# Will this change to a Trainium2 kernel pass its check?

The kernel runs 4 model parts in a row (eva02, gmlpl, whispd, pythia410) on the 8 cores of one Trainium2 chip. It is written with Tile and Bass and kept as a source tree under src/, which a build step joins into one file. The check builds it, runs it in the instruction-level simulator with the race detector on, and compares the outputs with a reference. The source before the change passes.

## The change

~~~diff
--- a/src/eva02/own.py
+++ b/src/eva02/own.py
@@ -33,24 +33,31 @@
     t = s.pool(env.nc.gpsimd.tensor_tensor(out=w.xo[:], in0=w.x1[:], in1=high(w.x1), op=Alu.subtract))
     s.keep(t, w.x1, w.xo)
 def seed_ffn(env, s, p, k, w, pair, whole):
-    eye = k.ident[:w.own, :w.own]
-    seeds = [(k.ones[:, :w.own], p.brow[1])] + [(eye, high(w.x1)), (eye, w.xo)] * whole
-    t = seed_rows(env, s, env.arena.pair(pair, 512, w.own), seeds)
+    eye = k.ident[:32, :32]
+    seeds = [(k.ones[:, :32], p.brow[1])] + [(eye, high(w.x1)), (eye, w.xo)] * whole
+    t = seed_rows(env, s, env.arena.pair(pair, 512, 32), seeds)
     s.keep(t, p.brow[1], k.ones, env.arena.pairs[pair])
     if whole:
         s.keep(t, w.x1, w.xo, k.ident)
 def sum_ffn(env, s, k, w, pair):
-    ps = env.arena.pair(pair, 512, w.own)
-    ticks = add_rows(env, s, k, ps, w.land, w.n, 16)
+    ps = env.arena.pair(pair, 512, 32)
+    ticks = add_rows(env, s, k, ps, w.land, 2, 16)
     s.keep(ticks[-1], w.land, k.picks[16][0])
     return ps, ticks
-def add_residual(env, s, w, ps, ticks, pair):
+def add_residual(env, s, w, pair, ticks, rows=slice(0, 32)):
     for h in range(2):
         cols = slice(h * 512, (h + 1) * 512)
         wait(env.nc.vector, ticks[h])
-        t = s.dve(env.nc.vector.tensor_tensor(out=w.out[:, cols], in0=ps[:, h, :], in1=w.x1[:, cols], op=Alu.add))
+        t = s.dve(env.nc.vector.tensor_tensor(out=w.out[rows, cols], in0=env.arena.pair(pair)[rows, h, :], in1=w.x1[rows, cols], op=Alu.add))
     s.keep(t, w.out, w.x1, env.arena.pairs[pair])
     return t
+def rest(env, s, p, k, w, pair):
+    rows = slice(32, 48)
+    ps = env.arena.pair(pair)[rows]
+    seed_rows(env, s, ps, [(k.ones[:, :16], p.brow[1])])
+    ticks = add_rows(env, s, k, ps, w.land[:, 2:3, :], 1, 16)
+    s.keep(ticks[-1], w.land, k.picks[16][0], p.brow[1], k.ones)
+    add_residual(env, s, w, pair, ticks, rows)
 def copy_out(env, s, w, ps, ready, pair):
     for h in range(2):
         wait(env.nc.scalar, ready[h])
--- a/src/eva02/pieces.py
+++ b/src/eva02/pieces.py
@@ -7,9 +7,12 @@
     def down(self, fill):
         for j in range(c.FFK):
             fill.add(lambda s, bank, j=j: self.turn_hidden(s, bank, j))
-        for i in range(self.w.n):
+        for i in range(self.w.n - 1):
             for h in range(2):
                 fill.add(lambda s, bank, i=i, h=h: self.down_half(s, bank, i, h), needs=i + h == 0)
+    def rest(self, fill):
+        for h in range(2):
+            fill.add(lambda s, bank, h=h: self.down_half(s, bank, self.w.n - 1, h))
     def turn_hidden(self, s, bank, j):
         nc, p, w = self.nc, self.p, self.w
         ps = self.env.arena.bank16(bank, w.n * 128, c.FFW)
--- a/src/eva02/steps.py
+++ b/src/eva02/steps.py
@@ -146,8 +146,11 @@
         else:
             own.seed_ffn(env, s, p, k, w, pair, False)
             ps, ticks = own.sum_ffn(env, s, k, w, pair)
-            done = own.add_residual(env, s, w, ps, ticks, pair)
+            done = own.add_residual(env, s, w, pair, ticks)
             norm.stats(s, w.out[:].rearrange("p (h n) -> p h n", h=2), [done, None], w.out)
+def finish_rest(env, k, p, pair):
+    with Section(env, "eva_out_rest") as s:
+        own.rest(env, s, p, k, p.w["b"], pair)
 def store(env, w):
     for i in w.slots:
         t = c.ORDER[i]
--- a/src/gmlpl/steps.py
+++ b/src/gmlpl/steps.py
@@ -43,7 +43,8 @@
         done = between(s)
         warm(env, s, k, 3)
         wait(env.nc.tensor, done)
-        env.fill.put(s, 4, (7, 3, 2))
+        env.fill.put(s, 3, (7, 3, 2))
+        warm(env, s, k, 1)
         normed = spatial.norm_gate(env, s, p, w, mv)
         mixed = spatial.mix(env, s, p, k, w, (4, 5, 6), normed, ps_done)
         s.keep(mixed, pairs[2], pairs[3], w.u)
--- a/src/schedule.py
+++ b/src/schedule.py
@@ -44,7 +44,6 @@
     eva.project(env, k, e, pipe)
     Source(env, w, k, env.fill)
     eload.third(env, e, stream)
-    wload.ffn_weights(env, w, stream)
     with meet(env, "a", ea.land[:]) as m:
         eva.attend(env, pipe, 4, turn_over=True)
         m.scatter(ea.part[:], a=16)
@@ -73,6 +72,7 @@
         m.scatter(ea.part[:], a=16)
     eva.gate_and_seeds(env, k, e, 1)
     gload.wout(env, g, stream, after=eb.ht)
+    wload.ffn_weights(env, w, stream)
     with meet(env, "a", ga.rows[:], env.y0[0:2]) as m:
         eva.finish(env, k, e, "a", 1, OwnNorm(env, ga))
         m.gather(ga.xn[:], SPREAD, a=16)
@@ -93,8 +93,9 @@
     wload.output_weights(env, w, stream, "o", after=ga.st_all)
     gmlp.project_main(env, k, g, "a")
     eva.collect_hidden(env, k, e, "b")
-    EvaPieces(env, e, k, eb).down(env.fill)
-    with meet(env, "a", w.land[:, 0, :], ga.land[:], w.xb[:], env.y1[0:2], eb.land[:], w.mg[:]) as m:
+    down = EvaPieces(env, e, k, eb)
+    down.down(env.fill)
+    with meet(env, "a", w.land[:, 0, :], ga.land[:], w.xb[:], env.y1[0:2], eb.land[:, 0:2, :], w.mg[:]) as m:
         gmlp.mix(env, k, g, lambda s: normalize(env, s, eb, None))
         m.scatter(g.part3[:], whisp.TO_OWNERS, a=wc.OWN)
         gmlp.partials(env, k, g)
@@ -106,9 +107,10 @@
         m.gather(ga.out[:], TO_DRAM, a=16)
         pload.keys(env, q, stream, pcache.CHUNKS[:3], after=w.xb)
         whisp.self_norm(env, k, w)
-        m.scatter(eb.part[:], a=16)
+        m.scatter(eb.part[:, 0:2, :], a=16)
         whisp.self_attend(env, k, w)
         m.gather(w.mix[:], STATS)
+    down.rest(env.fill)
     enter = Enter(env, g, k, gb)
     with meet(env, "a", gb.rows[:], w.pays[:]) as m:
         norm = OwnNorm(env, gb)
@@ -131,9 +133,10 @@
     eva.columns(env, k, q.cols)
     pythia.turn_keys(env, k, q, pcache.CHUNKS[:3])
     pcache.clear(env, q)
-    with meet(env, "a", w.land[:, 0, :], w.y[:]) as m:
+    with meet(env, "a", w.land[:, 0, :], eb.land[:, 2:3, :], w.y[:]) as m:
         whisp.feed_forward(env, k, w)
         m.scatter(w.pd[:], whisp.TO_OWNERS, a=wc.OWN)
+        m.scatter(eb.part[:, 2:3, :], a=16)
         whisp.seed_finish(env, k, w)
         gmlp.norm_gate(env, k, g, "b")
         pythia.turn_keys(env, k, q, pcache.CHUNKS[3:], (4, 5), (0, 1, 2))
@@ -141,6 +144,7 @@
         m.gather(w.y2own[:], whisp.TO_ALL)
     pload.values(env, q, stream, 0, after=w.y)
     pload.values(env, q, stream, 1)
+    eva.finish_rest(env, k, e, 1)
     pcache.tables(env, q)
     GmlpPieces(env, g, k, gb).output(env.fill)
     eva.pieces(env, 3)
--- a/src/whispd/enter.py
+++ b/src/whispd/enter.py
@@ -10,7 +10,6 @@
     nc = env.nc
     ps = env.arena.pair(pair, 384, c.OWN)
     seed_rows(env, s, ps, [(k.ones[:, :c.OWN], bias), (k.ident[:c.OWN, :c.OWN], p.x0)])
-    env.fill.put(s, 1)
     ticks = add_rows(env, s, k, ps, p.land, 1, c.OWN)
     s.keep(ticks[-1], p.land, p.x0, bias, k.picks[c.OWN][0], k.ident, k.ones)
     wait(nc.vector, ticks[0])
--- a/src/whispd/steps.py
+++ b/src/whispd/steps.py
@@ -39,7 +39,7 @@
         ticks = back(env, s, ps, p.mixt, p.wo, None)
         s.keep(ticks[-1], p.mixt, p.wo)
         t = norm_sum(env, s, p.ln[1], ps, ticks, p.hi, p.xn)
-        warm(env, s, k, 6)
+        env.fill.put(s, 2, (7, 5))
         ready = turn(env, s, p, k, p.xn, p.ht, (4, 6), "g_c", "b_c", t)
         low = low_part(env, s, ps, p.hi, p.lo)
         s.keep(ready, p.xn)
~~~

## Review

The diff splits the eva02 down projection: two of the three row groups of eb.part go out in the old meet, and the third goes out later through eb.land[:, 2:3, :] and finish_rest. What runs in src/schedule.py between the two scatters of eb.part and the call of finish_rest, and which loads or finishes stand there?

~~~text
$ cat -n src/schedule.py | sed -n '84,163p'
84	        gmlp.ahead(env, k, g)
85	        eva.finish_last(env, last)
86	        m.gather(eb.st_rows[:], STATS)
87	    with meet(env, "a", ga.st_all[:]) as m:
88	        gmlp.project_in(env, k, g, "a", main=False)
89	        m.gather(ga.st_rows[:], STATS)
90	    wenter.residual_rows(env, w)
91	    eva.store(env, ea)
92	    pload.down(env, q, stream, 0)
93	    wload.output_weights(env, w, stream, "o", after=ga.st_all)
94	    gmlp.project_main(env, k, g, "a")
95	    eva.collect_hidden(env, k, e, "b")
96	    EvaPieces(env, e, k, eb).down(env.fill)
97	    with meet(env, "a", w.land[:, 0, :], ga.land[:], w.xb[:], env.y1[0:2], eb.land[:], w.mg[:]) as m:
98	        gmlp.mix(env, k, g, lambda s: normalize(env, s, eb, None))
99	        m.scatter(g.part3[:], whisp.TO_OWNERS, a=wc.OWN)
100	        gmlp.partials(env, k, g)
101	        m.scatter(ga.part[:], a=16)
102	        whisp.enter_rows(env, k, w, g.bout, 1)
103	        m.gather(w.y1[:], whisp.TO_ALL)
104	        eva.pieces(env, 2, (7, 5))
105	        gmlp.finish(env, k, g, "a", ea.out, 1)
106	        m.gather(ga.out[:], TO_DRAM, a=16)
107	        pload.keys(env, q, stream, pcache.CHUNKS[:3], after=w.xb)
108	        whisp.self_norm(env, k, w)
109	        m.scatter(eb.part[:], a=16)
110	        whisp.self_attend(env, k, w)
111	        m.gather(w.mix[:], STATS)
112	    enter = Enter(env, g, k, gb)
113	    with meet(env, "a", gb.rows[:], w.pays[:]) as m:
114	        norm = OwnNorm(env, gb)
115	        eva.finish(env, k, e, "b", 2, norm)
116	        whisp.cross_enter(env, k, w, lambda s: norm.apply(s, eb.out, None))
117	        m.gather(gb.xn[:], SPREAD, a=16)
118	        whisp.cross_attend(env, k, w)
119	        m.scatter(w.pay[:], "R (S a) n -> S a R n", a=wc.OWN)
120	    wload.output_weights(env, w, stream, "co", after=w.mixt)
121	    pload.keys(env, q, stream, pcache.CHUNKS[3:])
122	    with meet(env, "a", w.xn[:], gb.st_all[:]) as m:
123	        whisp.join(env, k, w, enter)
124	        pload.attention_weights(env, q, stream, after=w.fm)
125	        pload.down(env, q, stream, 1)
126	        m.gather(w.xn2[:], whisp.TO_ALL)
127	        m.gather(gb.st_rows[:], STATS)
128	    pload.up(env, q, stream, after=w.xn)
129	    pload.bias_rows(env, q, stream)
130	    gmlp.store(env, ga)
131	    eva.columns(env, k, q.cols)
132	    pythia.turn_keys(env, k, q, pcache.CHUNKS[:3])
133	    pcache.clear(env, q)
134	    with meet(env, "a", w.land[:, 0, :], w.y[:]) as m:
135	        whisp.feed_forward(env, k, w)
136	        m.scatter(w.pd[:], whisp.TO_OWNERS, a=wc.OWN)
137	        whisp.seed_finish(env, k, w)
138	        gmlp.norm_gate(env, k, g, "b")
139	        pythia.turn_keys(env, k, q, pcache.CHUNKS[3:], (4, 5), (0, 1, 2))
140	        whisp.finish(env, k, w)
141	        m.gather(w.y2own[:], whisp.TO_ALL)
142	    pload.values(env, q, stream, 0, after=w.y)
143	    pload.values(env, q, stream, 1)
144	    pcache.tables(env, q)
145	    GmlpPieces(env, g, k, gb).output(env.fill)
146	    eva.pieces(env, 3)
147	    with meet(env, "a", gb.land[:], env.y0[2:5], q.land[:, 0, :], env.y1[2:4], q.y[:]) as m:
148	        pythia.tokens(env, k, q, w.y)
149	        eva.pieces(env, len(env.fill.left))
150	        m.scatter(gb.part[:], a=16)
151	        m.gather(eb.out[:], TO_DRAM, a=16)
152	        pythia.attend(env, k, q)
153	        m.scatter(q.part[:], whisp.TO_OWNERS, a=pc.OWN)
154	        whisp.store(env, w)
155	        eva.store(env, eb)
156	        gmlp.finish(env, k, g, "b", eb.out, 2)
157	        m.gather(gb.out[:], TO_DRAM, a=16)
158	        pythia.finish(env, k, q)
159	        m.gather(q.yown[:], whisp.TO_ALL)
160	    gmlp.store(env, gb)
161	    pythia.store(env, q)
162	def run(tc, ins, outs):
163	    env = Env(tc, ins, outs, ZONES)
~~~

Between line 109 and the new calls stand pload.attention_weights and pload.down at lines 124-125 and pload.up at 128, so eb.part, eb.land and eb.x1 live longer. From the hunk on src/eva02/steps.py: which branch of finish does "b" take, and which rows of w.out do the norm statistics read?

~~~text
$ cat -n src/eva02/steps.py | sed -n '104,168p'
104	        last.start(s)
105	        env.rank_on(env.nc.vector)
106	        env.fill.put(s, len(env.fill.left))
107	def finish_last(env, last):
108	    with Section(env, "eva_gate_out") as s:
109	        last.finish(s)
110	def gate_and_sums(env, k, p, pair):
111	    w = p.w["b"]
112	    with Section(env, "eva_gate_a") as s:
113	        gate_slots(env, s, k, p, p.w["a"], range(2), beside=lambda: own.seed_attention(env, s, p, k, w, pair))
114	        s.keep(own.sum_attention(env, s, k, w, pair), env.arena.pairs[pair])
115	def down(env, k, p, wave, slots=None, idle=0):
116	    w, pairs = p.w[wave], env.arena.pairs
117	    slots = range(w.n) if slots is None else slots
118	    with Section(env, f"eva_down_{wave}") as s:
119	        warm(env, s, k, idle)
120	        ready = None
121	        if 0 in slots:
122	            ps_done, mv = shared_stats.collect(env, s, k, w.st_all, w.mv, w.n, 6, c.EPS)
123	            s.keep(ps_done, pairs[3])
124	            env.fill.put(s, 2)
125	            ready = ffn.norm_hidden(env, s, p, k, w, mv, (4, 5, 6), ps_done)
126	            s.keep(s.now("act"), p.cols2.cols)
127	        used = {}
128	        for i in slots:
129	            used[i] = ffn.down_slot(env, s, p, w, i, i % 2, ready, used.get(i - 2))
130	def collect_hidden(env, k, p, wave):
131	    w = p.w[wave]
132	    with Section(env, f"eva_norm_{wave}") as s:
133	        done, mv = shared_stats.collect(env, s, k, w.st_all, w.mv, w.n, 6, c.EPS)
134	        s.keep(done, env.arena.pairs[3])
135	        s.keep(mv, w.mv)
136	        warm(env, s, k, 4)
137	def finish(env, k, p, wave, pair, norm, idle=0):
138	    w = p.w[wave]
139	    with Section(env, f"eva_out_{wave}") as s:
140	        warm(env, s, k, idle)
141	        if wave == "a":
142	            env.fill.put(s, 1)
143	            ps, ticks = own.sum_ffn(env, s, k, w, pair)
144	            done = own.copy_out(env, s, w, ps, norm.stats(s, ps, ticks, env.arena.pairs[pair]), pair)
145	            norm.apply(s, w.out, done)
146	        else:
147	            own.seed_ffn(env, s, p, k, w, pair, False)
148	            ps, ticks = own.sum_ffn(env, s, k, w, pair)
149	            done = own.add_residual(env, s, w, ps, ticks, pair)
150	            norm.stats(s, w.out[:].rearrange("p (h n) -> p h n", h=2), [done, None], w.out)
151	def store(env, w):
152	    for i in w.slots:
153	        t = c.ORDER[i]
154	        env.nc.sync.dma_start(out=env.outs[0][t * 128:(t + 1) * 128, :], in_=env.y0[i])
~~~

The printed lines show "b" in the else branch of finish, where norm.stats gets w.out whole; the number of rows read lies inside OwnNorm and was not shown. Which file defines OwnNorm, and where do src files place or mention land, part, x1, xo, out and ht?

~~~text
$ grep -rnE 'class OwnNorm|own = |\b(land|part|x1|xo|out|ht|whead|st_rows)\b.*(place|tile|at\(|take|sbuf|zone|Tile)|self\.(land|part|x1|xo|out|ht) ?=|down_half' src
src/gmlpl/project.py:22:            g = s.act(nc.scalar.activation(out=p.v[tile][:], in_=self.env.arena.bank(i, c.CH), func=Act.Gelu_apprx_tanh))
src/gmlpl/project.py:24:            st = s.dve(nc.vector.bn_stats(out=w.vst[:, i, :], in_=p.v[tile][:]))
src/gmlpl/plan.py:37:        self.part = t(f"g_part_{w}", [128, n, c.D])
src/gmlpl/plan.py:39:        self.out = t(f"g_out_{w}", [c.OWN, c.D])
src/gmlpl/plan.py:42:        self.ht = t(f"g_ht_{w}", [128, c.KT, n * 128])
src/gmlpl/plan.py:43:        self.land = t(f"g_land_{w}", [128, n, c.D])
src/gmlpl/steps.py:64:    env.nc.sync.dma_start(out=env.outs[1][rows, :].rearrange("(i p) d -> i p d", p=128), in_=env.y1[w.tiles[0]:w.tiles[-1] + 1])
src/gmlpl/enter.py:3:class OwnNorm:
src/gmlpl/pieces.py:38:        u = s.act(nc.scalar.activation(out=p.v[w.tiles[i]][:], in_=ps, func=Act.Gelu_apprx_tanh))
src/gmlpl/pieces.py:58:            t = s.dve(self.nc.vector.bn_stats(out=self.w.vst[:, i, :], in_=self.p.v[tile][:]))
src/gmlpl/spatial.py:32:        s.keep(out[-1], p.v[tile])
src/common/constants.py:18:        self.picks, self.own = {}, {}
src/whispd/plan.py:14:        self.wdown = t("w_wdown", [128, c.FK, c.D])
src/whispd/plan.py:25:        self.y2own = t("w_y2own", [c.OWN, c.D])
src/whispd/plan.py:38:        self.land = t("w_land", [c.T, 1, c.D])
src/whispd/plan.py:63:        self.ht = t("w_ht", [128, c.KT, c.T])
src/pythia410/plan.py:17:        self.wdown = [None, a["front"].take("p_wdown1", [128, c.FK, c.D // 2])]
src/pythia410/plan.py:44:        self.part = t("p_part", [c.B, c.D])
src/pythia410/plan.py:45:        self.land = t("p_land", [c.B, 1, c.D])
src/pythia410/plan.py:61:        self.yown = t("p_yown", [c.OWN, c.D])
src/build.py:67:        self.own = bound(n for n in self.tree.body if n not in self.drop)
src/build.py:195:        where.append((len(out), name.replace(".", "/") + ".py"))
src/eva02/plan.py:11:        self.ht = t("e_ht", [128, c.KT, c.TOKENS])
src/eva02/plan.py:22:        self.wdown = t("e_wdown", [c.FFW, c.FFK, c.D])
src/eva02/plan.py:47:        t, n, own = zone.take, len(c.WAVES[w]), c.own_rows(w)
src/eva02/plan.py:49:        self.land = t(f"e_land_{w}", [128, n, c.D])
src/eva02/plan.py:51:        self.ht = t(f"e_ht2_{w}", [128, c.KT, n * 128])
src/eva02/plan.py:52:        self.part = t(f"e_part_{w}", [128, n, c.D])
src/eva02/plan.py:56:        self.xo = t(f"e_xo_{w}", [own, c.D])
src/eva02/plan.py:57:        self.x1 = t(f"e_x1_{w}", [own, c.D], F32)
src/eva02/plan.py:66:        self.out = env.arena["link"].take(f"e_out_{w}", [own, c.D])
src/eva02/pieces.py:12:                fill.add(lambda s, bank, i=i, h=h: self.down_half(s, bank, i, h), needs=i + h == 0)
src/eva02/pieces.py:25:    def down_half(self, s, bank, i, h):
~~~

The grep placed OwnNorm in src/gmlpl/enter.py:3 and the eva02 tiles in src/eva02/plan.py: e_wdown at 22, land 49, ht 51, part 52, xo 56, x1 57 and out 66. Which zone or arena holds each of them?

~~~text
$ cat -n src/eva02/plan.py | sed -n '5,75p'
5	class Plan:
6	    def __init__(self, env, k):
7	        a, s = env.arena, env.src
8	        t = a["front"].take
9	        self.x = [t(f"e_x{i}", [128, c.D]) for i in range(c.SLOTS)]
10	        self.xn = [t(f"e_xn{i}", [128, c.D]) for i in range(c.SLOTS)]
11	        self.ht = t("e_ht", [128, c.KT, c.TOKENS])
12	        self.wk, self.wq, self.wv = (t(f"e_w{n}", [128, c.KT, c.COLS]) for n in "kqv")
13	        self.cs = t("e_cs", [128, 2, c.SLOTS, 32])
14	        self.csx = t("e_csx", [128, 2, c.SLOTS, 128])
15	        self.ga16 = t("e_ga16", [128, 2, c.KT])
16	        self.ga = t("e_ga", [128, 2, c.KT], F32)
17	        self.raw = t("e_rawk", [128, c.TOKENS])
18	        self.ln1 = [NormBuffers(a["front"], f"e_ln1_{i}", 128, c.D, k.power) for i in range(c.SLOTS)]
19	        self.turnsin = [t("e_turnsin0", [128, c.TOKENS])]
20	        a["front"].rewind()
21	        self.wgu = t("e_wgu", [128, c.KT, 2, c.FF])
22	        self.wdown = t("e_wdown", [c.FFW, c.FFK, c.D])
23	        t = a["main"].take
24	        self.brow = [None, t("e_brow1", [1, c.D])]
25	        self.bgu = t("e_bgu", [1, 2, c.FF])
26	        self.silu = [t(f"e_silu{i}", [128, c.FF]) for i in range(2)]
27	        vec = [(n, s("eva02_" + n), 128) for n in ("g_m", "b_m")] + [(n, s("eva02_" + n), c.FFW) for n in ("g_hid", "b_hid")]
28	        self.cols2 = Columns(env, a["main"], "e2", 6, vec)
29	        env.main_free = a["main"].at
30	        self.brow[0] = t("e_brow0", [1, c.D])
31	        self.cos = t("e_cos", [128, c.TOKENS])
32	        self.sin = t("e_sin", [128, c.TOKENS])
33	        self.rot = t("e_rot", [128, 128])
34	        self.turnsin.append(t("e_turnsin1", [128, 384]))
35	        self.bq8 = t("e_bq8", [128, 1], F32)
36	        self.kk = t("e_kk", [128, c.TOKENS])
37	        self.v = t("e_v", [128, c.SLOTS, c.COLS])
38	        self.neg = [t(f"e_neg{i}", [128, 1], F32) for i in range(2)]
39	        self.sum = [t(f"e_sum{i}", [128, 1], F32) for i in range(2)]
40	        self.p = [t(f"e_p{i}", [128, c.TOKENS]) for i in range(2)]
41	        self.pt = [t(f"e_pt{i}", [128, c.TOKENS]) for i in range(2)]
42	        self.wo = t("e_wo", [128, c.D])
43	        self.w = {w: Wave(env, a["wave_" + w], k, w) for w in c.WAVES}
44	        self.cols = Columns(env, a["main"], "e", 6, [(n, s("eva02_" + n), 128) for n in ("b_q", "b_k", "b_v")])
45	class Wave:
46	    def __init__(self, env, zone, k, w):
47	        t, n, own = zone.take, len(c.WAVES[w]), c.own_rows(w)
48	        self.name, self.slots, self.own, self.n = w, c.WAVES[w], own, n
49	        self.land = t(f"e_land_{w}", [128, n, c.D])
50	        self.rows = t(f"e_rows_{w}", [128, n, c.D])
51	        self.ht = t(f"e_ht2_{w}", [128, c.KT, n * 128])
52	        self.part = t(f"e_part_{w}", [128, n, c.D])
53	        self.raw = t(f"e_raw_{w}", [128, n * 128])
54	        self.q = t(f"e_q_{w}", [128, n * 128])
55	        self.mixt = t(f"e_mixt_{w}", [128, n * 128])
56	        self.xo = t(f"e_xo_{w}", [own, c.D])
57	        self.x1 = t(f"e_x1_{w}", [own, c.D], F32)
58	        self.xn = t(f"e_xn2_{w}", [own, c.D])
59	        self.ln = NormBuffers(zone, f"e_ln2_{w}", own, c.D, k.power)
60	        self.hid = t(f"e_hid_{w}", [128, n, c.FF])
61	        self.hst = t(f"e_hst_{w}", [128, n, STATS], F32)
62	        self.st_rows = t(f"e_str_{w}", [n * STATS, 128], F32)
63	        self.st_all = t(f"e_sta_{w}", [n * STATS, 8, 128], F32)
64	        self.mv = t(f"e_mv_{w}", [128, n, 2], F32)
65	        self.hidt = t(f"e_hidt_{w}", [c.FFW, c.FFK, n * 128])
66	        self.out = env.arena["link"].take(f"e_out_{w}", [own, c.D])
~~~

src/eva02/plan.py rewinds the zone front at 20 and puts e_wgu and e_wdown there at 21-22; land, ht2, part, xo, x1 and hidt are in the zone of the wave, and out is in link. src/pythia410/plan.py:17 also took p_wdown1 from front: what else is laid over front there?

~~~text
$ cat -n src/pythia410/plan.py | sed -n '5,64p'
5	class Plan:
6	    def __init__(self, env, k):
7	        a, s = env.arena, env.src
8	        zone = a["wave_a"]
9	        zone.rewind()
10	        self.kt = zone.take("p_kt", [128, c.B, c.KEYS])
11	        self.kc = [zone.take(f"p_kc{i}", [128, c.CHUNK, c.COLS]) for i in range(c.B // c.CHUNK)]
12	        assert zone.at <= env.block_diagonal
13	        zone.rewind(env.block_diagonal)
14	        self.qd = zone.take("p_qd", [128, c.B, 2 * c.B])
15	        a["front"].rewind()
16	        self.vc = [a["front"].take(f"p_vc{i}", [128, n, c.COLS]) for i, n in enumerate(c.SPLIT)]
17	        self.wdown = [None, a["front"].take("p_wdown1", [128, c.FK, c.D // 2])]
18	        assert a["front"].at <= env.gmlp_weights
19	        a["front"].rewind(env.gmlp_positions[0])
20	        self.wdown[0] = a["front"].take("p_wdown0", [128, c.FK, c.D // 2])
21	        assert a["front"].at <= env.gmlp_positions[1]
22	        zone = a["side"]
23	        zone.rewind()
24	        t = zone.take
25	        self.wqkv = t("p_wqkv", [128, c.KT, 3, c.COLS])
26	        self.wo = t("p_wo", [128, c.D])
27	        self.bqkv = t("p_bqkv", [1, 3, c.COLS])
28	        self.cs = t("p_cs", [c.B, 2, c.ROT])
29	        self.tab = t("p_tab", [c.B, 2, 4, c.ROT])
30	        self.ha = t("p_ha", [128, c.KT, c.B])
31	        self.hm = t("p_hm", [128, c.KT, c.B])
32	        vec = [(n, s("pythia410_" + n), 128) for n in ("g_a", "b_a", "g_m", "b_m", "b_up")]
33	        self.cols = Columns(env, zone, "p", 6, vec)
34	        assert zone.at <= env.whisp_kept
35	        zone.rewind(env.whisp_source[0])
36	        self.brow = [t(f"p_brow{i}", [1, c.D]) for i in range(2)]
37	        assert zone.at <= env.whisp_source[1]
38	        zone.rewind(env.whisp_outputs)
39	        self.wup = t("p_wup", [128, c.KT, c.FF])
40	        self.hid = t("p_hid", [128, c.FK, c.B])
41	        zone = a["main"]
42	        zone.rewind(env.main_free)
43	        t = zone.take
44	        self.part = t("p_part", [c.B, c.D])
45	        self.land = t("p_land", [c.B, 1, c.D])
46	        assert zone.at <= env.whisp_y[0]
47	        zone.rewind(env.whisp_y[1])
48	        self.x = t("p_x", [c.B, c.D])
49	        self.xn = t("p_xn", [c.B, c.D])
50	        self.ln = NormBuffers(zone, "p_ln", c.B, c.D, k.power)
51	        self.rt = t("p_rt", [c.B, 4, 4, c.ROT], F32)
52	        self.qkv = t("p_qkv", [c.B, 3, c.COLS])
53	        self.vt = t("p_vt", [128, c.B])
54	        self.neg = t("p_neg", [2 * c.B, 1], F32)
55	        self.sum = t("p_sum", [2 * c.B, 1], F32)
56	        self.p = t("p_p", [2 * c.B, c.KEYS])
57	        self.pt = t("p_pt", [128, 2 * c.B])
58	        self.pn = t("p_pn", [1, 2 * c.B])
59	        self.new = t("p_new", [128, c.B], F32)
60	        self.mixt = t("p_mixt", [128, c.B])
61	        self.yown = t("p_yown", [c.OWN, c.D])
62	        self.y = t("p_y", [c.B, c.D])
~~~

src/pythia410/plan.py:15-17 rewinds front and lays p_vc and p_wdown1 over the start that e_wgu and e_wdown occupy, while e_brow1 lies below env.main_free. The two late down_half pieces still read e_wdown. What must each loader in src/pythia410/load.py wait for before it writes p_wdown1 and p_vc?

~~~text
$ cat -n src/pythia410/load.py | sed -n '1,50p'
1	from src.pythia410 import config as c
2	def rows(tile, past, first, n):
3	    return [(tile, tile[:, :, h * c.HD:(h + 1) * c.HD], past[first:first + n, h].rearrange("b s e -> s b e")) for h in range(2)]
4	def keys(env, p, stream, chunks, after=None):
5	    stream.load(*[rows(p.kc[i], env.src("pythia410_k_past"), i * c.CHUNK, c.CHUNK) for i in chunks], after=after)
6	def values(env, p, stream, part, after=None):
7	    stream.load(rows(p.vc[part], env.src("pythia410_v_past"), part * c.SPLIT[0], c.SPLIT[part]), after=after)
8	def by_k(env, n):
9	    return env.src("pythia410_w_" + n).rearrange("(k p) n -> p k n", p=128)
10	def attention_weights(env, p, stream, after=None):
11	    s = env.src
12	    small = p.cols.loads() + [(p.cs, p.cs[:, i, :], env.ins["pythia410_" + n][0].partition_broadcast(c.B)) for i, n in enumerate(("cos", "sin"))]
13	    small += [(p.bqkv, p.bqkv[:, i, :], s("pythia410_b_" + n).unsqueeze(0)) for i, n in enumerate(("q", "k", "v"))]
14	    stream.load(small, [(p.wqkv, p.wqkv[:, :, i, :], by_k(env, n)) for i, n in enumerate(("q", "k", "v"))], [(p.wo, p.wo[:], s("pythia410_w_o"))], after=after)
15	def up(env, p, stream, after=None):
16	    stream.load([(p.wup, p.wup[:], by_k(env, "up"))], after=after)
17	def down(env, p, stream, h, after=None):
18	    stream.load([(p.wdown[h], p.wdown[h][:], by_k(env, "down")[:, :, h * 512:(h + 1) * 512])], after=after)
19	def bias_rows(env, p, stream):
20	    stream.load([(p.brow[i], p.brow[i][:], env.src("pythia410_b_" + n).unsqueeze(0)) for i, n in enumerate(("o", "down"))])
~~~

src/pythia410/load.py:17-18 gives pload.down a plain stream.load with after=None at src/schedule.py:125, so these lines do not show whether it waits for readers of e_wdown. The diff also relies on fill.put, meet, keep, add_rows and arena.pair. In which files and at which lines are those defined?

~~~text
$ grep -rnE 'def (add_rows|seed_rows|keep|put|load|add|pieces|meet|scatter|gather|wait|pair|bank|bank16|take|cross_enter|join|cross_attend|warm|pick\w*|rewind|stats|norm_sum|back)\(|class (Stream|Fill|Meet|Section|Arena|Zone|Env)|picks\[' src
src/gmlpl/output.py:26:    s.keep(ticks[-1], w.land, p.bout, k.picks[16][0], k.ident, k.ones)
src/gmlpl/enter.py:6:    def stats(self, s, sums, ticks, home):
src/gmlpl/pieces.py:55:    def stats(self, s):
src/common/warm.py:3:def warm(env, s, k, n):
src/common/warm.py:17:class Fill:
src/common/warm.py:20:    def add(self, work, needs=False):
src/common/warm.py:24:    def put(self, s, n=1, banks=(BANK,), hold=False):
src/common/section.py:19:def wait(engine, *ticks):
src/common/section.py:26:class Section:
src/common/section.py:55:    def keep(self, ticks, *tensors):
src/common/arena.py:7:class Zone:
src/common/arena.py:10:    def take(self, name, shape, dtype=BF16):
src/common/arena.py:20:    def rewind(self, to=None):
src/common/arena.py:22:class Arena:
src/common/arena.py:37:    def bank(self, i, n=512, rows=128):
src/common/arena.py:39:    def bank16(self, i, n=1024, rows=128):
src/common/arena.py:41:    def pair(self, i, n=512, rows=128):
src/common/stream.py:2:class Stream:
src/common/stream.py:8:    def load(self, *groups, queue="sp", after=None):
src/common/constants.py:21:            self.picks[a] = (wide, at)
src/common/env.py:7:class Env:
src/common/own.py:2:def pick(k, n, b, a=16):
src/common/own.py:3:    wide, at = k.picks[a]
src/common/own.py:5:def seed_rows(env, s, ps, seeds, free=None):
src/common/own.py:11:def add_rows(env, s, k, ps, land, n, a, fresh=False):
src/common/exchange.py:6:class Meeting:
src/common/exchange.py:13:    def gather(self, src, pattern, **sizes):
src/common/exchange.py:15:    def scatter(self, src, pattern=SCATTER, **sizes):
src/common/exchange.py:18:def meet(env, stream, *dsts):
src/whispd/steps.py:28:def cross_enter(env, k, p, beside):
src/whispd/steps.py:35:def cross_attend(env, k, p):
src/whispd/steps.py:50:def join(env, k, p, other):
src/whispd/steps.py:91:        s.keep(ticks[-1], p.land, k.picks[c.OWN][0])
src/whispd/enter.py:15:    s.keep(ticks[-1], p.land, p.x0, bias, k.picks[c.OWN][0], k.ident, k.ones)
src/whispd/block.py:27:def norm_sum(env, s, buf, ps, ticks, hi, xn):
src/whispd/block.py:58:def back(env, s, ps, at, w, ready):
src/whispd/cross_attention.py:47:def join(env, s, p, beside):
src/pythia410/output.py:48:    s.keep(ticks[1], p.land, p.x, *p.brow, k.picks[c.OWN][0], k.own[c.OWN], k.ones)
src/build.py:158:def load(name):
src/eva02/front.py:136:    def add(self):
(44 lines in all)
~~~

The grep placed the loader in src/common/stream.py:2-8, keep in src/common/section.py:55 and put in src/common/warm.py:24. The hazard on e_wdown turns on what load waits for when after is None and on its place in the queue. What does Stream.load wait for, and does after= hold back the loads behind it?

~~~text
$ cat -n src/common/stream.py | sed -n '1,40p'
1	RING = 12
2	class Stream:
3	    def __init__(self, env, ring=RING):
4	        self.env = env
5	        self.sems = [env.tc.alloc_semaphore(f"load_{i}") for i in range(ring)]
6	        self.next = 0
7	        self.queues = {"sp": env.nc.sync, "act": env.nc.scalar}
8	    def load(self, *groups, queue="sp", after=None):
9	        issue = self.queues[queue]
10	        done = {}
11	        with self.env.tc.tile_critical(name="load", done=done):
12	            if after is not None:
13	                issue.keepalive_nop([issue.lower_ap(after[:])])
14	            for group in groups:
15	                sem = self.sems[self.next % len(self.sems)]
16	                self.next += 1
17	                count = 0
18	                for _, out, src in group:
19	                    issue.dma_start(out=out, in_=src).then_inc(sem, 16)
20	                    count += 16
21	                done[(sem, count)] = list({id(t): t[:] for t, _, _ in group}.values())
22	                if after is not None:
23	                    done[(sem, count)].append(after[:])
24	                    after = None
~~~

Stream.load issues its DMAs inside tile_critical in queue order; after= adds a no-op naming that tile and lists the tile in the first done entry, and done reports the loaded tiles. The diff splits the pieces in src/eva02/pieces.py: does each down_half keep e_wdown, hidt and part for its readers, or only the last one?

~~~text
$ cat -n src/eva02/pieces.py | sed -n '1,42p'
1	from concourse.mybir import ActivationFunctionType as Act
2	from src.common.section import wait
3	from src.eva02 import config as c
4	class Pieces:
5	    def __init__(self, env, p, k, w):
6	        self.env, self.nc, self.p, self.k, self.w = env, env.nc, p, k, w
7	    def down(self, fill):
8	        for j in range(c.FFK):
9	            fill.add(lambda s, bank, j=j: self.turn_hidden(s, bank, j))
10	        for i in range(self.w.n):
11	            for h in range(2):
12	                fill.add(lambda s, bank, i=i, h=h: self.down_half(s, bank, i, h), needs=i + h == 0)
13	    def turn_hidden(self, s, bank, j):
14	        nc, p, w = self.nc, self.p, self.w
15	        ps = self.env.arena.bank16(bank, w.n * 128, c.FFW)
16	        for i in range(w.n):
17	            tr = nc.tensor.transpose(ps[:, i * 128:(i + 1) * 128], w.hid[:, i, j * c.FFW:(j + 1) * c.FFW], self.k.ident[:])
18	        t = s.pe(tr)
19	        yield
20	        wait(nc.scalar, t)
21	        u = s.act(nc.scalar.activation(out=w.hidt[:, j, :], in_=ps, func=Act.Identity, scale=p.cols2("g_hid", j), bias=p.cols2("b_hid", j)))
22	        s.keep(t, w.hid, self.k.ident)
23	        s.keep(u, w.hidt, p.cols2.cols)
24	        return u
25	    def down_half(self, s, bank, i, h):
26	        nc, p, w, cols = self.nc, self.p, self.w, slice(h * 512, (h + 1) * 512)
27	        ps = self.env.arena.bank(bank)
28	        for j in range(c.FFK):
29	            mm = nc.tensor.matmul(ps, lhsT=w.hidt[:, j, i * 128:(i + 1) * 128], rhs=p.wdown[:, j, cols], start=j == 0, stop=j == c.FFK - 1)
30	        t = s.pe(mm)
31	        yield
32	        wait(nc.scalar, t)
33	        u = s.act(nc.scalar.copy(w.part[:, i, cols], ps))
34	        s.keep(t, w.hidt, p.wdown)
35	        s.keep(u, w.part)
36	        return u
~~~

Yes: lines 34-35 keep hidt, p.wdown and part in each half. Open hazards: e_wdown and wave_b bytes reused while the late halves live; the two pieces drained after pload.down; OwnNorm reading rows 32:48 of eb.out before finish_rest; banks 7 and 5 in cross attention. Which lines rewind zones, drain the fill, set w.fm, and read sums in OwnNorm?

~~~text
$ grep -rnE 'rewind\(|fill\.put|wave_|FFK ?=|FFK,|OWN ?=|def own_rows|[pw]\.fm\b|self\.fm\b|\bsums\b|WAVES ?=' src
src/gmlpl/config.py:10:WAVES = {"a": (0, 1), "b": (2, 3)}
src/gmlpl/config.py:11:OWN = 32
src/gmlpl/output.py:22:def own_rows(env, s, p, k, w, x, pair):
src/gmlpl/plan.py:29:            a["wave_" + w].rewind()
src/gmlpl/plan.py:30:        self.w = {w: Wave(env, a["wave_" + w], k, w) for w in c.WAVES}
src/gmlpl/plan.py:31:        self.part3 = a["wave_a"].take("g_part3", [96, c.D])
src/gmlpl/steps.py:46:        env.fill.put(s, 4, (7, 3, 2))
src/gmlpl/enter.py:6:    def stats(self, s, sums, ticks, home):
src/gmlpl/enter.py:7:        sums = [(sums[:c.OWN, 0, :], ticks[0]), (sums[:c.OWN, 1, :c.D - 512], ticks[1])]
src/gmlpl/enter.py:8:        self.section, self.ready = s, row_stats(self.env, s, self.w.ln, sums, c.EPS)
src/schedule.py:32:ZONES = (("const", 1792), ("front", 43520), ("main", 22528), ("wave_a", 33920), ("wave_b", 44288), ("side", 58496), ("link", 8192))
src/schedule.py:124:        pload.attention_weights(env, q, stream, after=w.fm)
src/schedule.py:171:        env.block_diagonal = env.arena["wave_a"].end - 9216
src/common/arena.py:20:    def rewind(self, to=None):
src/whispd/config.py:7:OWN = 12
src/whispd/plan.py:26:        a["side"].rewind(at)
src/whispd/plan.py:33:        a["side"].rewind(at)
src/whispd/plan.py:46:        zone.rewind(env.main_free)
src/whispd/plan.py:50:        zone.rewind(at)
src/whispd/plan.py:52:        zone.rewind(at)
src/whispd/plan.py:59:        zone.rewind(at)
src/whispd/plan.py:75:        self.fm = t("w_fm", [c.OWN, 4, 24], F32)
src/whispd/plan.py:76:        zone = env.arena["wave_a"]
src/whispd/plan.py:78:        zone.rewind(start)
src/whispd/plan.py:80:        zone.rewind(start)
src/whispd/plan.py:83:        zone.rewind(start)
src/whispd/plan.py:85:        zone.rewind(start)
src/whispd/steps.py:19:        env.fill.put(s, len(env.fill.left), (7, 5))
src/whispd/steps.py:54:        env.fill.put(s, 2, (7, 6))
src/whispd/steps.py:60:            env.fill.put(s, 2, (7, 6))
src/whispd/steps.py:66:        env.fill.put(s, len(env.fill.left), (6, 7))
src/whispd/enter.py:9:def own_rows(env, s, p, k, bias, pair):
src/whispd/enter.py:13:    env.fill.put(s, 1)
src/whispd/cross_attention.py:18:    env.fill.put(s, 1, hold=True)
src/whispd/cross_attention.py:51:    view = lambda i, n: p.fm[:, i, :n * 12].rearrange("p (i j s) -> p i j s", i=n, j=4)
src/whispd/cross_attention.py:61:    wait(nc.vector, s.act(nc.scalar.activation(out=p.fm[:, 1, :], in_=p.fm[:, 1, :], func=Act.Exp)))
src/whispd/cross_attention.py:65:    dve(nc.vector.reciprocal(p.fm[:, 3, :12], p.fm[:, 2, :12]))
src/whispd/cross_attention.py:68:        share = p.fm[:, 1, i * 12:(i + 1) * 12].rearrange("p (j h) -> p j h", j=4).unsqueeze(3).to_broadcast([c.OWN, 4, 3, 64])
src/whispd/cross_attention.py:73:    s.keep(done, p.pays, p.fm)
src/pythia410/config.py:5:OWN = 6
(71 lines in all)
~~~

OwnNorm.stats cuts sums to c.OWN = 32 rows (src/gmlpl/enter.py:7, src/gmlpl/config.py:11), so rows 32:48 are not read there. The grep also showed src/gmlpl/plan.py:29-30 rewinding wave_b for gb, the zone that also holds eb.land, eb.part and eb.x1, which now live past line 112. Which gb tiles land on those offsets?

~~~text
$ cat -n src/gmlpl/plan.py | sed -n '5,64p'
5	from src.gmlpl import config as c
6	class Plan:
7	    def __init__(self, env, k):
8	        a, s = env.arena, env.src
9	        t = a["front"].take
10	        env.gmlp_weights = a["front"].at
11	        self.win = t("g_win", [128, c.KT, 2, c.CH])
12	        self.wout = t("g_wout", [128, c.CK, c.D])
13	        at = a["front"].at
14	        self.wpos = t("g_wpos", [128, c.TILES, c.TOKENS])
15	        env.gmlp_positions = at, a["front"].at
16	        self.wt = t("g_wt", [128, c.TILES, c.TOKENS])
17	        self.gs = t("g_gs", [128, c.CH])
18	        self.bs = t("g_bs", [128, c.CH])
19	        self.v = [t(f"g_v{i}", [128, c.CH]) for i in range(c.TILES)]
20	        t = a["link"].take
21	        self.bv = t("g_bv", [1, c.CH])
22	        self.bpos = t("g_bpos", [1, c.TOKENS])
23	        self.bout = t("g_bout", [1, c.D])
24	        me = env.rank_on(env.nc.sync)
25	        vec = [(n, s("gmlpl_" + n + "0"), 128) for n in ("g_a", "b_a")]
26	        vec += [("b_u", env.ins["gmlpl_b_in0"][bass.ds(me * c.CH, c.CH)], 128)]
27	        self.cols = Columns(env, a["link"], "g", 6, vec)
28	        for w in c.WAVES:
29	            a["wave_" + w].rewind()
30	        self.w = {w: Wave(env, a["wave_" + w], k, w) for w in c.WAVES}
31	        self.part3 = a["wave_a"].take("g_part3", [96, c.D])
32	class Wave:
33	    def __init__(self, env, zone, k, w):
34	        t, n = zone.take, len(c.WAVES[w])
35	        self.name, self.tiles, self.n = w, c.WAVES[w], n
36	        self.tokens = slice(self.tiles[0] * 128, self.tiles[-1] * 128 + 128)
37	        self.part = t(f"g_part_{w}", [128, n, c.D])
38	        self.xn = t(f"g_xn_{w}", [c.OWN, c.D])
39	        self.out = t(f"g_out_{w}", [c.OWN, c.D])
40	        self.ln = NormBuffers(zone, f"g_ln_{w}", c.OWN, c.D, k.power)
41	        self.rows = t(f"g_rows_{w}", [128, n, c.D])
42	        self.ht = t(f"g_ht_{w}", [128, c.KT, n * 128])
43	        self.land = t(f"g_land_{w}", [128, n, c.D])
44	        self.u = t(f"g_u_{w}", [128, c.CK, n * 128])
45	        self.vst = t(f"g_vst_{w}", [128, n, STATS], F32)
46	        self.st_rows = t(f"g_str_{w}", [n * STATS, 128], F32)
47	        self.st_all = t(f"g_sta_{w}", [n * STATS, 8, 128], F32)
48	        self.mv = t(f"g_mv_{w}", [128, n, 2], F32)
~~~

In src/gmlpl/plan.py:37-48, g_part, xn, out, ln, rows, ht, land, u, vst, st_rows, st_all and mv pack from the start of wave_b; whether st_all reaches the third slot of eb.part turns on widths not shown. Which config sizes, NormBuffers takes and PSUM pairs in whispd settle the overlap there, and banks 7 and 5?

~~~text
$ grep -rnE '^(D|KT|CH|CK|FF|FFW|FFK|FK|B|SPLIT|STATS|D,.*)\b *=|pair\([0-9]|zone\.take\(|^def (self_|cross_)|tile_critical|warm\(env, s, k, 6\)|^STATS' src
src/gmlpl/config.py:2:D = 768
src/gmlpl/config.py:3:KT = D // 128
src/gmlpl/config.py:4:CH = 384
src/gmlpl/config.py:5:CK = CH // 128
src/common/norm.py:4:STATS = 6
src/common/norm.py:15:        self.st = zone.take(f"{name}_st", [rows, parts, STATS], F32)
src/common/norm.py:16:        self.mv = zone.take(f"{name}_mv", [rows, 2], F32)
src/common/section.py:33:        self.guard = self.env.tc.tile_critical(name=self.name, done=self.done)
src/common/stream.py:11:        with self.env.tc.tile_critical(name="load", done=done):
src/common/constants.py:8:        self.ident = zone.take("ident", [128, 128], BF16)
src/common/constants.py:9:        self.ident32 = zone.take("ident32", [128, 128], F32)
src/common/constants.py:10:        self.power = zone.take("power", [128, 1], F32)
src/common/constants.py:11:        self.ones = zone.take("ones_row", [1, 128], BF16)
src/common/constants.py:12:        self.prime = zone.take("prime", [1, 1], F32)
src/common/constants.py:20:            wide = zone.take(f"pick{a}", [8 * a, width], BF16)
src/common/constants.py:27:            self.own[a] = zone.take(f"own{a}", [8 * a, a], BF16)
src/common/constants.py:28:        self.half = zone.take("half", [96, 48], BF16)
src/common/columns.py:10:        self.rows = zone.take(f"{prefix}_rows", [n, 128], BF16)
src/common/columns.py:11:        self.cols = zone.take(f"{prefix}_cols", [128, n], F32)
src/common/exchange.py:5:STATS = "R p f -> S p R f"
src/whispd/self_attention.py:35:    t01 = s.dve(nc.vector.tensor_reduce(out=neg[:, 0:2], in_=a.pair(0, c.T, c.HALF), axis=AX.X, op=Alu.max, negate=True))
src/whispd/config.py:3:D = 768
src/whispd/config.py:4:KT = D // 128
src/whispd/config.py:14:FF = 384
src/whispd/config.py:15:FK = FF // 128
src/whispd/steps.py:15:def self_norm(env, k, p):
src/whispd/steps.py:20:def self_attend(env, k, p):
src/whispd/steps.py:28:def cross_enter(env, k, p, beside):
src/whispd/steps.py:30:        ps = env.arena.pair(0, 384, c.T)
src/whispd/steps.py:35:def cross_attend(env, k, p):
src/whispd/steps.py:38:        ps = a.pair(0, 384, c.T)
src/whispd/steps.py:42:        warm(env, s, k, 6)
src/whispd/steps.py:55:        ps = a.pair(0, 384, c.OWN)
src/whispd/steps.py:84:        t = seed_rows(env, s, env.arena.pair(0, 384, c.OWN), [(k.ones[:, :c.OWN], p.brow[2]), (eye, p.oh), (eye, p.ol)])
src/whispd/steps.py:89:        ps = a.pair(0, 384, c.OWN)
src/pythia410/config.py:2:D = 1024
src/pythia410/config.py:3:KT = D // 128
src/pythia410/config.py:4:B = 48
src/pythia410/config.py:10:FF = 512
src/pythia410/config.py:11:FK = FF // 128
(49 lines in all)
~~~

The widths are D = 768, CH = 384, CK = 3, STATS = 6 for gmlp, and cross_attend uses pair 0 at src/whispd/steps.py:38; the other banks it uses are not all shown. add_rows and meet were not read. Does the changed kernel pass the check?

## Verdict

1. The third slot of eb.land now lives until finish_rest, that of eb.part until its scatter in the later meet, and e_wdown is read until cross_attend.
2. e_wdown against p_wdown1: both lie in front (src/eva02/plan.py:20-22, src/pythia410/plan.py:15-17), and pload.down has no after. self_norm drains the fill (src/whispd/steps.py:19) before down.rest; the new put of two stands in cross_attend, called at src/schedule.py:118, ahead of the load at 125. Each half keeps p.wdown (src/eva02/pieces.py:34), so the load likely waits for those readers.
3. wave_b is rewound for gb. With D 768, gb.part, xn, out, rows, ht and land take 3072+1536+1536+3072+3072+3072 = 15360 bytes; u adds 1536, st_rows 512, st_all 4096: 21504 plus small tiles. The third eb.part slot starts at 3*6144+4096 = 22528, likely clear. The third eb.land slot (4096-6144) meets gb.xn, sent in the meet at 113, and gb.out, likely written by gmlp.finish at 156; its landing and reading fall between.
4. OwnNorm.stats reads 32 rows; rows 32:48 of eb.out are filled before the gather at 151.
5. Banks 7 and 5 miss pair 0 and turn banks 4 and 6. The landing and send orders agree in both meets.
6. Open: the load semaphore ring after ffn_weights moves, meet with sliced tiles, and add_rows on a view. None weighs enough; the front overlap weighs most and is likely ordered.

Forecast: passes.

## The check

~~~text
tile_stack_eva02_gmlpl_whispd_pythia410.py: 50 modules, 2734 lines
Relative error of output 0 in the simulator: 5.331e-03
Relative error of output 1 in the simulator: 6.434e-03
Relative error of output 2 in the simulator: 7.829e-03
Relative error of output 3 in the simulator: 8.282e-03
1 passed
~~~

## What the pass rests on

The check passed, so the forecast held, without showing which order carries it. The front overlap still weighs most: the late halves read e_wdown and pload.down then writes p_wdown1. How does Zone.take make overlapping tiles, as raw addresses or as Tile slots with releases, which decides how a load placed too early would fail?

~~~text
$ cat -n src/common/arena.py | sed -n '1,50p'
1	from concourse import mybir
2	BF16, F32, U8 = mybir.dt.bfloat16, mybir.dt.float32, mybir.dt.uint8
3	WIDTH = {BF16: 2, F32: 4, U8: 1}
4	BASE = 16512
5	TOP = 229312
6	HOME = (0, 0, 1, 1, 2, 2, 3, 4)
7	class Zone:
8	    def __init__(self, nc, name, start, end):
9	        self.nc, self.name, self.start, self.end, self.at, self.high = nc, name, start, end, start, start
10	    def take(self, name, shape, dtype=BF16):
11	        size = WIDTH[dtype]
12	        for n in shape[1:]:
13	            size *= n
14	        size = (size + 31) // 32 * 32
15	        assert self.at + size <= self.end, f"zone {self.name}: {name} needs {size} bytes, {self.end - self.at} left"
16	        tensor = self.nc.alloc_sbuf_tensor_at(name, list(shape), dtype, offset=self.at)
17	        self.at += size
18	        self.high = max(self.high, self.at)
19	        return tensor
20	    def rewind(self, to=None):
21	        self.at = self.start if to is None else to
22	class Arena:
23	    def __init__(self, nc, zones):
24	        self.nc = nc
25	        assert nc.sbuf_base <= BASE
26	        self.slab = nc.alloc_sbuf_tensor("arena", [128, TOP - nc.sbuf_base], U8)
27	        at, self.zones = BASE, {}
28	        for name, size in zones:
29	            self.zones[name] = Zone(nc, name, at, at + size)
30	            at += size
31	        assert at <= TOP, f"zones reach {at - TOP} bytes past the end"
32	        self.pairs = [nc.alloc_psum_tensor(f"banks{i}", [128, 1 + (i < 3), 512], F32) for i in range(5)]
33	    def __getitem__(self, name):
34	        return self.zones[name]
35	    def homes(self, banks):
36	        return [self.pairs[i] for i in sorted({HOME[b] for b in banks})]
37	    def bank(self, i, n=512, rows=128):
38	        return self.pairs[HOME[i]][:rows, i % 2 if i < 6 else 0, :n]
39	    def bank16(self, i, n=1024, rows=128):
40	        return self.pairs[HOME[i]][:].bitcast(BF16)[:rows, i % 2 if i < 6 else 0, :n]
41	    def pair(self, i, n=512, rows=128):
42	        return self.pairs[i][:rows, :, :n]
~~~

The arena lines show how overlapping tiles are made. The other half is the reading side: what does Section do at its end with the tiles passed to keep?

~~~text
$ cat -n src/common/section.py | sed -n '15,75p'
15	        if isinstance(t, (list, tuple)) and not isinstance(t, Tick):
16	            yield from flat(t)
17	        elif t is not None:
18	            yield t
19	def wait(engine, *ticks):
20	    top = {}
21	    for t in flat(ticks):
22	        if t.n > top.get(t.line, 0):
23	            top[t.line] = t.n
24	    for line, n in top.items():
25	        engine.wait_ge(line.sem, n)
26	class Section:
27	    def __init__(self, env, name):
28	        self.env, self.name, self.done = env, name, {}
29	        self.lines, self.kept, self.used, self.primed = env.lines, {}, {}, None
30	    def __enter__(self):
31	        for line in self.lines.values():
32	            line.n = 0
33	        self.guard = self.env.tc.tile_critical(name=self.name, done=self.done)
34	        self.guard.__enter__()
35	        return self
36	    def __exit__(self, *error):
37	        if error[0] is None:
38	            self.env.fill.settle(self)
39	            for (_, line), (tensor, n) in self.kept.items():
40	                self.done.setdefault((line.sem, n), []).append(tensor[:])
41	            for line in self.lines.values():
42	                if line.n:
43	                    self.done.setdefault((line.sem, line.n), [])
44	        return self.guard.__exit__(*error)
45	    def pe(self, inst):
46	        return self.lines["pe"].mark(inst)
47	    def act(self, inst):
48	        return self.lines["act"].mark(inst)
49	    def dve(self, inst):
50	        return self.lines["dve"].mark(inst)
51	    def pool(self, inst):
52	        return self.lines["pool"].mark(inst)
53	    def now(self, name):
54	        return self.lines[name].now
55	    def keep(self, ticks, *tensors):
56	        for tick in flat([ticks]):
57	            for tensor in tensors:
58	                key = tensor.name, tick.line
59	                if tick.n > self.kept.get(key, (None, 0))[1]:
60	                    self.kept[key] = tensor, tick.n
~~~

Zone.take places raw tensors at fixed offsets (src/common/arena.py:16); Section turns keep entries into done (src/common/section.py:39-40). What does the check report when pload.down stands ahead of cross_attend, where the late halves read e_wdown?

The order of src/schedule.py guards e_wdown: cross_attend at line 118 of the source before the change issues the two late down_half pieces, and pload.down for half 1 comes after it at line 125. p_wdown1 is a raw tensor in front that likely shares bytes with e_wdown. With the load ahead of cross_attend, the late matmuls should read weights of pythia410 through e_wdown, and the check on the last writer of the bytes should report a bad read.

~~~diff
--- a/src/schedule.py
+++ b/src/schedule.py
@@ -117,6 +117,7 @@
         eva.finish(env, k, e, "b", 2, norm)
         whisp.cross_enter(env, k, w, lambda s: norm.apply(s, eb.out, None))
         m.gather(gb.xn[:], SPREAD, a=16)
+        pload.down(env, q, stream, 1)
         whisp.cross_attend(env, k, w)
         m.scatter(w.pay[:], "R (S a) n -> S a R n", a=wc.OWN)
     wload.output_weights(env, w, stream, "co", after=w.mixt)
@@ -124,7 +125,6 @@
     with meet(env, "a", w.xn[:], gb.st_all[:]) as m:
         whisp.join(env, k, w, enter)
         pload.attention_weights(env, q, stream, after=w.fm)
-        pload.down(env, q, stream, 1)
         m.gather(w.xn2[:], whisp.TO_ALL)
         m.gather(gb.st_rows[:], STATS)
     pload.up(env, q, stream, after=w.xn)
~~~

The check should fail with a bad read: a matmul of down_half likely reads e_wdown where p_wdown1 was written last, reported as potentially conflicting with p_wdown1.

~~~text
tile_stack_eva02_gmlpl_whispd_pythia410.py: 50 modules, 2734 lines
E   concourse.bass_interp.WorkerFailure: Worker process crashed during simulation: 1 (exit code 1), 2 (exit code 1), 3 (exit code 1), 4 (exit code 1), 5 (exit code 1), 6 (exit code 1), 7 (exit code 1), 8 (exit code 1)
E   Worker 1 raised RuntimeError: Attempt to read data for sbuf tensor timed_kernel/e_wdown_147 (id: 49) accessed memory that's potentially conflicting with
E     - timed_kernel/p_wdown1_327 (debug: Some(OpDebugInfo(OpDebugInfoData { op_name: None, tensorizer_id: None, filename: Some("tile_stack_eva02_gmlpl_whispd_pythia410.py"), lineno: Some(103), bass_funcname: Some("common_arena__Zone.take"), kernel_name: Some("test_tile_stack_eva02_gmlpl_whispd_pythia410:timed_kernel"), 
E    [len(self.mem_ids) = 259]
E   caused by RuntimeError: in instruction I-2481: OpDebugInfo(OpDebugInfoData { op_name: None, tensorizer_id: None, filename: Some("tile_stack_eva02_gmlpl_whispd_pythia410.py"), lineno: Some(699), bass_funcname: Some("eva02_pieces__Pieces.down_half"), kernel_name: Some("test_tile_stack_eva02_gmlpl_whispd_pythia410:timed_kernel"), 
E   (The other workers' errors are in this exception's `raised`, and on stderr.)
1 failed
~~~

## Why

In src/eva02/plan.py and src/pythia410/plan.py, e_wdown and p_wdown1 are taken from the zone front, each after a rewind, and Zone.take in src/common/arena.py places raw tensors at offsets. The change leaves the last two down_half pieces, queued by down.rest, to the put in cross_attend, whose call in src/schedule.py still stands before pload.down for half 1; that version passed. With only that load moved ahead of cross_attend, the run failed: down_half read e_wdown from bytes potentially conflicting with p_wdown1. This bears out the place of the load. The runs do not isolate the keep of p.wdown in down_half or the reuse of wave_b. In these runs, the kernel held with the load of p_wdown1 called after the last down_half reading e_wdown, and failed with it called before the two late halves.

Read before the verdict: src/schedule.py:84-163, src/eva02/steps.py:104-168, src/eva02/plan.py:5-75, src/pythia410/plan.py:5-64, src/pythia410/load.py:1-50, src/common/stream.py:1-40, src/eva02/pieces.py:1-42, src/gmlpl/plan.py:5-64.
